# Will this change to a Trainium2 kernel pass its check?

The kernel runs 3 model parts in a row (vitl, musicgen, llama1b) on the 8 cores of one Trainium2 chip. It is written with Tile and Bass and kept as a source tree under src/, which a build step joins into one file. The check builds it, runs it in the instruction-level simulator with the race detector on, and compares the outputs with a reference. The source before the change passes.

## The change

~~~diff
--- a/src/common/stream.py
+++ b/src/common/stream.py
@@ -1,5 +1,5 @@
 RING = 24
-RUN = 256
+RUN = 1024
 class Stream:
     def __init__(self, core):
         self.core, self.next = core, 0
--- a/src/llama1b/down.py
+++ b/src/llama1b/down.py
@@ -1,24 +1,32 @@
 from src.common.ops import F, LEFT, QUAD, RIGHT, quarter
 from src.common.owner import COLS
 from src.llama1b.config import ROWS
-def down(k, p, c, groups):
-    nc, bank = k.nc, k.banks[c]
-    with k.section(f"llama_down{c}{groups[0]}") as s:
-        for m in (m for g in groups for m in (2 * g, 2 * g + 1)):
-            ins = nc.tensor.matmul(bank[0:ROWS, :], lhsT=p.hidT[m // 2][:, m % 2, :], rhs=p.down[m // 2][:, m % 2, 512 * c : 512 * c + 512], start=m == 0, stop=m == 7)
-        n = s.pe(ins)
-        s.until(s.pe, *(t[g] for g in groups for t in (p.hidT, p.down)))
+def down(k, p, groups, columns=(0, 1, 2, 3)):
+    nc = k.nc
+    with k.section(f"llama_down{groups[0]}{columns[0]}") as s:
+        for g in groups:
+            for m in (2 * g, 2 * g + 1):
+                for c in columns:
+                    ins = nc.tensor.matmul(k.banks[c][0:ROWS, :], lhsT=p.hidT[g][:, m % 2, :], rhs=p.down[g][:, m % 2, 512 * c : 512 * c + 512], start=m == 0, stop=m == 7)
+                    if m == 7:
+                        s.pe(ins)
         if groups[-1] < 3:
-            s.until(s.pe, bank)
+            s.pe(ins)
+        s.until(s.pe, *(t[g] for g in groups for t in (p.hidT, p.down)), *(k.banks[c] for c in columns))
+        if groups[-1] < 3:
             return
-        out, cols = p.send[c // 2], (LEFT, RIGHT)[c % 2]
-        if c % 2 == 0:
-            nc.scalar.wait_ge(s.pe.sem, n)
-            s.act(nc.scalar.activation(out=out[:, cols], in_=bank[0:ROWS, :], func=F.Copy))
-        else:
-            nc.vector.wait_ge(s.pe.sem, n)
-            s.dve(nc.vector.tensor_copy(out=out[:, cols], in_=bank[0:ROWS, :]))
-        s.until(s.act if c % 2 == 0 else s.dve, out, bank)
+        for i, c in enumerate(columns):
+            out, cols, n = p.send[c // 2], (LEFT, RIGHT)[c % 2], s.pe.n - len(columns) + 1 + i
+            if c % 2 == 0:
+                nc.scalar.wait_ge(s.pe.sem, n)
+                s.act(nc.scalar.activation(out=out[:, cols], in_=k.banks[c][0:ROWS, :], func=F.Copy))
+            else:
+                nc.vector.wait_ge(s.pe.sem, n)
+                s.dve(nc.vector.tensor_copy(out=out[:, cols], in_=k.banks[c][0:ROWS, :]))
+            s.ends(s.act if c % 2 == 0 else s.dve, k.banks[c])
+        for q in {c // 2 for c in columns}:
+            s.until(s.act, p.send[q])
+            s.until(s.dve, p.send[q])
 def own(k, p, q):
     nc, bank, top = k.nc, k.banks[2 * q], k.half[0].top
     with k.section(f"llama_own{q}") as s:
--- a/src/llama1b/gate.py
+++ b/src/llama1b/gate.py
@@ -5,8 +5,11 @@
     bank = k.banks[g]
     with k.section(f"llama_gate{g}") as s:
         for i, (w, m) in enumerate((w, m) for w in (p.gate, p.up) for m in (2 * g, 2 * g + 1)):
-            group(k, s, by_core(bank[:, ROWS * i : ROWS * i + ROWS]), [(w[j // 4][:, j % 4, 128 * m : 128 * m + 128], p.xT[:, :, j, :]) for j in range(8)])
-        s.until(s.pe, p.xT, *p.gate[0:2], *p.up[0:2], bank)
+            cols = slice(128 * m, 128 * m + 128)
+            merged = [(w[0][:, j, cols], p.xT[:, :, j, :]) for j in range(4)]
+            apart = [(w[1 + 2 * a][:, j, cols], by_core(p.xg[a][:, j, :])) for a in (0, 1) for j in range(4)]
+            group(k, s, by_core(bank[:, ROWS * i : ROWS * i + ROWS]), merged + apart)
+        s.until(s.pe, p.xT, *p.xg, *(w[i] for w in (p.gate, p.up) for i in (0, 1, 3)), bank)
 def hidden(k, p, g):
     nc, bank, act, dve = k.nc, k.banks[g], k.nc.scalar, k.nc.vector
     gate, up, mid = p.g[g % 2], p.u[g % 2], p.act[g % 2]
--- a/src/llama1b/merge.py
+++ b/src/llama1b/merge.py
@@ -22,7 +22,7 @@
 class Merging:
     def __init__(self, k, p):
         self.k, self.p = k, p
-        self.units = [(w, j, side) for t in (0, 4) for w in (p.gate, p.up) for side in (0, 1) for j in range(t, t + 4)]
+        self.units = [(w, j, side) for w in (p.gate, p.up) for j in range(4) for side in (0, 1)]
     def some(self, n, half):
         now, self.units = self.units[:n], self.units[n:]
         merge(self.k, self.p, now, self.k.half_banks(half))
--- a/src/llama1b/plan.py
+++ b/src/llama1b/plan.py
@@ -16,6 +16,7 @@
         self.odd = hid("odd", [128, ROWS])
         self.square, self.root = hid("square", [128, 8, ROWS]), hid("root", [ROWS, 2], F32)
         self.parts, self.scale = hid("parts", [ROWS, 2, ROWS]), hid("scale", [128, ROWS], F32)
+        self.xg = many(2, "xg", [128, 4, ROWS])
         self.diag = a.place("all", "l_diag", [128, 2, 8, 128], BF16, at=0)
         self.xT = a.place("hT", "l_xT", [128, 8, 8, 12], BF16, at=0)
         w = k.half[0]
--- a/src/llama1b/rows.py
+++ b/src/llama1b/rows.py
@@ -6,6 +6,14 @@
     spread(k, "llama_odd", w, w.top, k.consts.odd, p.odd)
 def by_core(ap):
     return ap.rearrange("p (r u) -> p r u", r=8)
+def gain(k, p):
+    with k.section("llama_gain") as s:
+        for a in (0, 1):
+            by_tile = k.first[f"g{a}"][:, 4:8].unsqueeze(2).unsqueeze(3).broadcast_to([128, 4, 8, 12])
+            s.dve(k.nc.vector.tensor_tensor(out=p.xg[a][:].rearrange("p j (r u) -> p j r u", r=8), in0=p.xT[:, :, 4:8, :].rearrange("p r j u -> p j r u"),
+                                            in1=by_tile, op=A.mult))
+            s.ends(s.dve, p.xg[a])
+        s.until(s.dve, p.xT, k.first.wide)
 def scale(k, p):
     nc, bank, r, eye = k.nc, k.banks[7], p.root, k.consts.ident[0:ROWS, 0:ROWS]
     with k.section("llama_scale") as s:
--- a/src/schedule.py
+++ b/src/schedule.py
@@ -44,7 +44,7 @@
     enter(k, v, m, l)
     out = vitl(k, v, m, l, merging)
     musicgen(k, v, m, l, merging, out)
-    llama1b(k, m, l, merging, outs)
+    llama1b(k, v, m, l, merging, outs)
 def enter(k, v, m, l):
     x, (first, second) = k.x, k.half
     vitl_enter.load(k, v)
@@ -53,7 +53,7 @@
     vitl_enter.load_biases(k, v)
     consts.build(k)
     mine, (early, _, _) = v.loads(), m.loads()
-    k.stream.pump(mine[:3], "vitl_load")
+    k.stream.pump(mine[:5], "vitl_load")
     consts.preload(k, F.Exp)
     vitl_enter.scales(k, v)
     k.first.spread(7)
@@ -63,29 +63,28 @@
     llama_merge.diagonals(k, l)
     consts.rest(k)
     v.cols.spread(6)
-    consts.fill(k, 9, 1, v.wk[:, 0:4, :])
+    consts.fill(k, 7, 1, v.wk[:, 0:4, :])
     vitl_enter.heads(k, v, 0)
     k.stream.pump(k.gains.loads(), "gain_load", behind=[first.hT])
-    k.stream.pump(mine[3:], "vitl_load3", behind=[second.hT])
-    k.stream.pump(early[:8], "mg_load")
+    k.stream.pump([*mine[5:], *early[:6]], "load0", behind=[second.hT])
     vitl_enter.heads(k, v, 1)
 def vitl(k, v, m, l, merging):
     x, (first, second) = k.x, k.half
     own = [vitl_own.attention(k, v, h) for h in (0, 1)]
     out = [vitl_own.result(k, v, h) for h in (0, 1)]
-    loads, (early, up, _) = l.loads(), m.loads()
+    loads, (early, _, _) = l.loads(), m.loads()
     vitl_attn.peaks(k, v, 0)
     consts.fill(k, 8, 4, v.wk[:, 0:4, :])
     vitl_attn.divide(k, v, 0)
     vitl_attn.turn(k, v, 0)
-    k.gains.spread(4)
     vitl_attn.weigh(k, v, 0)
     vitl_attn.project(k, v, 0)
     x.scatter_half(first)
     vitl_attn.peaks(k, v, 1)
     own[0].open()
+    k.gains.spread(3)
     fold.products(k, "vitl_fold", [vitl_mlp.products(v)], 3)
-    consts.fill(k, 4, 2)
+    consts.fill(k, 4, 2, v.wo[:, 0:512])
     vitl_attn.divide(k, v, 1)
     vitl_attn.turn(k, v, 1, (0,))
     own[0].sums()
@@ -105,9 +104,9 @@
     fold.products(k, "mg_fold", mg_prepare.products(m, "attn"), 3)
     fold.biases(k, "mg_fold_out", mg_prepare.products(m, "attn"), 3)
     own[1].open()
-    consts.fill(k, 6, 2)
+    consts.fill(k, 8, 2, v.wo[:, 0:512])
     vitl_mlp.up(k, v, 0, (0, 1, 2))
-    k.stream.pump([*early[8:], *loads[0:2], *up], "load1", behind=[first.hT])
+    k.stream.pump([*early[6:], *loads[0:2]], "load1", behind=[first.hT])
     own[1].sums()
     vitl_mlp.up(k, v, 0, (3,))
     own[1].scales()
@@ -123,21 +122,20 @@
     out[0].open()
     mg_prepare.source_flip(k, m)
     mg_prepare.scale(k, m, "wk", "g_a", range(4, 8))
-    merging.some(1, 0)
     mg_prepare.source(k, m)
     mg_prepare.scale(k, m, "wv", "g_a", range(4))
+    consts.fill(k, 4, 3, v.wo[:, 0:512])
     out[0].sums()
-    consts.fill(k, 3, 3)
+    consts.fill(k, 2, 3, v.wo[:, 0:512])
     out[0].scales()
-    vitl_mlp.up(k, v, 1, (0,))
+    consts.fill(k, 2, 3, v.wo[:, 0:512])
     out[0].normalize()
-    vitl_mlp.up(k, v, 1, (1,))
     out[0].leave()
     x.normed(first)
+    vitl_mlp.up(k, v, 1)
+    vitl_mlp.down(k, v, 1)
+    x.scatter_half(second)
     mg_prepare.scale(k, m, "wv", "g_a", range(4, 8))
-    vitl_mlp.up(k, v, 1, (2, 3))
-    vitl_mlp.down(k, v, 1)
-    x.scatter_half(second)
     consts.preload(k, F.Exp)
     return out[1]
 def musicgen(k, v, m, l, merging, out):
@@ -145,41 +143,40 @@
     own = [mg_own.attention(k, h, v.y[h]) for h in (0, 1)]
     cross = [mg_own.cross(k, h) for h in (0, 1)]
     result = mg_own.result(k, 0)
-    loads, (_, _, down) = l.loads(), m.loads()
+    loads, (_, up, down) = l.loads(), m.loads()
     mg_attn.heads(k, m, 0)
     k.stream.pump(loads[2:5], "load2", behind=[first.hT])
+    mg_attn.peaks(k, m, 0)
+    consts.fill(k, 5, 7)
+    mg_attn.divide(k, m, 0)
     out.open()
-    mg_attn.peaks(k, m, 0)
-    merging.some(2, 1)
-    mg_attn.divide(k, m, 0)
     out.sums()
     mg_attn.turn(k, m, 0)
     out.scales()
     mg_attn.weigh(k, m, 0)
     mg_attn.project(k, m, 0)
     x.scatter_half(first)
+    out.normalize()
+    out.leave()
+    x.normed(second)
     own[0].open()
     merging.some(3, 0)
-    out.normalize()
-    out.leave()
-    x.normed(second)
     fold.products(k, "mg_fold_c", mg_prepare.products(m, "cross"), 3)
     fold.biases(k, "mg_fold_c_out", mg_prepare.products(m, "cross"), 3)
     mg_prepare.scale(k, m, "cq", "g_c")
     own[0].sums()
-    consts.fill(k, 3, 3)
+    consts.fill(k, 2, 3)
     own[0].scales()
-    mg_attn.heads(k, m, 1, ("qk",))
+    consts.fill(k, 2, 3)
     own[0].normalize()
     own[0].leave()
     x.normed(first)
-    mg_attn.heads(k, m, 1, ("v",))
+    mg_attn.heads(k, m, 1)
     own[0].low()
     mg_attn.peaks(k, m, 1)
-    merging.some(4, 0)
     mg_attn.divide(k, m, 1)
     mg_cross.query(k, m, 0)
-    k.stream.pump([*loads[5:6], *down, *loads[6:7]], "load3", behind=[first.hT])
+    k.stream.pump([*up, *down, *loads[5:6]], "load3", behind=[first.hT])
     k.pool_after(first.hT)
     seen = x.gather(6, v.y[0], first.rows, hold=True)
     mg_attn.turn(k, m, 1)
@@ -193,18 +190,19 @@
     mg_cross.project(k, m, 0)
     x.scatter_half(first)
     cross[0].open()
-    merging.some(3, 0)
-    fold.products(k, "mg_fold_m", mg_prepare.products(m, "mlp"), 3)
-    fold.biases(k, "mg_fold_m_out", mg_prepare.products(m, "mlp"), 3)
-    mg_prepare.scale(k, m, "up", "g_m")
+    merging.some(4, 0)
     own[1].open()
     cross[0].sums()
-    own[1].sums()
+    fold.products(k, "mg_fold_m", mg_prepare.products(m, "mlp"), 3)
     cross[0].scales()
-    own[1].scales()
+    fold.biases(k, "mg_fold_m_out", mg_prepare.products(m, "mlp"), 3)
+    consts.fill(k, 2, 2)
     cross[0].normalize()
     cross[0].leave()
     x.normed(first)
+    own[1].sums()
+    mg_prepare.scale(k, m, "up", "g_m")
+    own[1].scales()
     own[1].normalize()
     own[1].leave()
     x.normed(second)
@@ -212,70 +210,71 @@
     own[1].low()
     merging.some(4, 0)
     consts.preload(k, F.Gelu_apprx_tanh)
-    consts.fill(k, 4, 3)
+    consts.fill(k, 3, 3)
     mg_mlp.up(k, m, 0)
-    k.stream.pump(loads[7:9], "load4", behind=[first.hT])
+    k.stream.pump(loads[6:8], "load4", behind=[first.hT])
     seen()
-    mg_cross.query(k, m, 1)
     mg_mlp.down(k, m, 0)
     x.scatter_half(first)
-    k.pool_after(first.recv[1])
-    x.gather(7, v.y[1], second.rows)
     result.open()
     consts.preload(k, F.Exp)
+    mg_cross.query(k, m, 1)
     mg_cross.peaks(k, m, 1)
-    merging.some(5, 0)
+    merging.some(3, 0)
     result.sums()
     llama_rows.leave(k, l)
     x.gather(4, l.odd, l.xT)
     mg_cross.divide(k, m, 1)
     mg_cross.turn(k, m, 1)
-    merging.some(6, 0)
+    merging.some(len(merging.units), 0)
     mg_cross.weigh(k, m, 1)
     mg_cross.project(k, m, 1)
     x.scatter_half(second)
-    cross[1].open()
-def llama1b(k, m, l, merging, outs):
+def llama1b(k, v, m, l, merging, outs):
     x, (first, second) = k.x, k.half
     loads, cross, result = l.loads(), mg_own.cross(k, 1), mg_own.result(k, 1)
+    llama_rows.gain(k, l)
     llama_gate.gate(k, l, 0)
-    k.stream.pump(loads[9:12], "load5", behind=[l.xT])
+    k.stream.pump(loads[8:12], "load5", behind=[l.xT])
     llama_rows.scale(k, l)
     llama_gate.gate(k, l, 1)
+    consts.preload(k, F.Silu)
+    llama_gate.hidden(k, l, 0)
+    cross.open()
+    llama_gate.gate(k, l, 2)
+    llama_gate.hidden(k, l, 1)
     cross.sums()
-    merging.some(len(merging.units), 1)
-    llama_gate.gate(k, l, 2)
+    llama_gate.gate(k, l, 3)
+    llama_gate.hidden(k, l, 2)
     cross.scales()
+    llama_gate.hidden(k, l, 3)
     cross.normalize()
-    llama_gate.gate(k, l, 3)
+    llama_down.down(k, l, (0, 1))
     cross.leave()
     x.normed(second)
-    consts.preload(k, F.Silu)
-    for g in range(4):
-        llama_gate.hidden(k, l, g)
+    seen = x.gather(7, v.y[1], second.rows, hold=True)
     cross.low()
     consts.preload(k, F.Gelu_apprx_tanh)
+    llama_down.down(k, l, (2,))
+    mg_mlp.up(k, m, 1)
+    llama_down.down(k, l, (3,))
+    for q in (0, 1):
+        x.scatter(q, l.send[q], l.recv[q])
+    mg_mlp.down(k, m, 1)
+    seen()
+    x.scatter_half(second)
     x.gather(6, first.top, first.rows1)
     for w in k.half:
         store_half(k, outs[0], w.h, w.rows)
-    for c in (0, 1):
-        llama_down.down(k, l, c, (0, 1, 2, 3))
-    x.scatter(0, l.send[0], l.recv[0])
-    mg_mlp.up(k, m, 1)
     store_half(k, outs[1], 0, first.rows1)
-    llama_down.down(k, l, 2, (0, 1, 2, 3))
-    mg_mlp.down(k, m, 1)
-    x.scatter_half(second)
     llama_down.own(k, l, 0)
     x.gather(4, l.y[0], l.all[0])
-    llama_down.down(k, l, 3, (0, 1, 2, 3))
-    x.scatter(1, l.send[1], l.recv[1])
+    llama_down.own(k, l, 1)
+    x.gather(5, l.y[1], l.all[1])
     store(k.nc.sync, outs[2][:, 0:1024], l.all[0], 12)
+    store(k.nc.scalar, outs[2][:, 1024:2048], l.all[1], 12)
     result.open()
     result.sums()
-    x.gather(5, second.top, second.rows1)
-    llama_down.own(k, l, 1)
-    x.gather(0, l.y[1], l.all[1])
+    x.gather(7, second.top, second.rows1)
     store_half(k, outs[1], 1, second.rows1)
-    store(k.nc.scalar, outs[2][:, 1024:2048], l.all[1], 12)
 
~~~

## Review

The change reorders src/schedule.py, adds the tile xg in plan.py, raises RUN in stream.py and rewrites down. How does src/llama1b/plan.py place its tiles, and where does the new xg fall among them?

~~~text
$ cat -n src/llama1b/plan.py | sed -n '1,35p'
1	from src.common.ops import BF16, F32
2	from src.common.stream import behind_own
3	from src.llama1b.config import ROWS
4	class Plan:
5	    def __init__(self, k):
6	        a, ins = k.arena, k.ins
7	        self.ins = {n.removeprefix("llama1b_"): ins[n] for n in ins if n.startswith("llama1b_")}
8	        pieces = lambda n, shape: [a.place(f"llama_{n}", f"llama_{n}{i}", shape, BF16, at=8192 * i) for i in range(4)]
9	        self.gate, self.up = pieces("gate", [128, 4, 1024]), pieces("up", [128, 4, 1024])
10	        self.down = pieces("down", [128, 2, 2048])
11	        hid = lambda name, shape, dtype=BF16: a.place("llama_hid", f"l_{name}", shape, dtype)
12	        many = lambda n, name, *spec: [hid(f"{name}{i}", *spec) for i in range(n)]
13	        self.hidT = many(4, "hidT", [128, 2, ROWS])
14	        self.g, self.u, self.act = (many(2, name, [128, 2, ROWS], F32) for name in ("g", "u", "act"))
15	        self.y = many(2, "y", [128, 256])
16	        self.odd = hid("odd", [128, ROWS])
17	        self.square, self.root = hid("square", [128, 8, ROWS]), hid("root", [ROWS, 2], F32)
18	        self.parts, self.scale = hid("parts", [ROWS, 2, ROWS]), hid("scale", [128, ROWS], F32)
19	        self.diag = a.place("all", "l_diag", [128, 2, 8, 128], BF16, at=0)
20	        self.xT = a.place("hT", "l_xT", [128, 8, 8, 12], BF16, at=0)
21	        w = k.half[0]
22	        self.send, self.recv = w.send, w.recv
23	        self.all = [a.place("all", f"l_all{q}", [128, 8, 256], BF16) for q in (0, 1)]
24	        g = self.ins["g_m"]
25	        self.gains = [("g0", g[0:1024]), ("g1", g[1024:2048])]
26	    def wide(self, name):
27	        w = self.ins[name]
28	        for half in (0, 1):
29	            rows = behind_own(w[1024 * half : 1024 * half + 1024, :])
30	            for q in (0, 2):
31	                yield rows[:, q : q + 2, :]
32	    def loads(self):
33	        rows = self.ins["w_down"][:, :].rearrange("(m p) e -> p m e", p=128)
34	        gate, up = (list(zip(t, self.wide(n))) for t, n in ((self.gate, "w_gate"), (self.up, "w_up")))
35	        return [w[i] for t in (0, 1) for w in (gate, up) for i in (t, t + 2)] + [(t, rows[:, 2 * i : 2 * i + 2, :]) for i, t in enumerate(self.down)]
~~~

plan.py places its tiles through k.arena, with xg last in llama_hid. How are offsets and sharing of tiles decided in src/common/arena.py?

~~~text
$ cat -n src/common/arena.py | sed -n '1,51p'
1	from src.common.ops import BF16, F32
2	SIZE = {BF16: 2, F32: 4}
3	BASE, END = 16512, 229344
4	KB = 1024
5	WEIGHTS = {
6	    "vitl_wq": 2 * KB, "vitl_wk": 2 * KB, "vitl_wv": 2 * KB, "vitl_wo": 2 * KB,
7	    "vitl_up": 8 * KB, "vitl_down": 8 * KB,
8	    "mg_wq": 2 * KB, "mg_wk": 2 * KB, "mg_wv": 2 * KB, "mg_wo": 2 * KB,
9	    "mg_cq": 2 * KB, "mg_ck": 1536, "mg_cv": 1536, "mg_co": 2 * KB,
10	    "mg_up": 8 * KB, "mg_down": 8 * KB,
11	    "llama_gate": 32 * KB, "llama_up": 32 * KB, "llama_down": 32 * KB,
12	}
13	WORK = {
14	    "all": 2 * 4 * KB,
15	    "hT": 2 * 3 * KB,
16	    "send": 4 * 2 * KB,
17	    "recv": 4 * 2 * KB,
18	    "probs": 4 * 1536,
19	    "flipT": 4 * 1536,
20	    "heads": 3840,
21	    "own": 2 * 2 * KB,
22	    "const": 7 * KB,
23	}
24	def _ends(start, sizes):
25	    out = {}
26	    for name, size in sizes.items():
27	        out[name] = (start, start + size)
28	        start += size
29	    return out, start
30	PLAN, _w = _ends(0, WEIGHTS)
31	_work, _top = _ends(_w, WORK)
32	PLAN |= _work
33	PLAN["vitl_entry"] = PLAN["llama_down"]
34	PLAN["vitl_y"] = PLAN["mg_ck"]
35	PLAN["vitl_rows"] = (PLAN["vitl_wq"][0], PLAN["vitl_wo"][1])
36	PLAN["mg_rows"] = (PLAN["mg_wq"][0], PLAN["mg_wo"][1])
37	PLAN["llama_hid"] = (PLAN["vitl_up"][0], PLAN["vitl_down"][1])
38	assert BASE + _top <= END, BASE + _top - END
39	class Arena:
40	    def __init__(self, nc):
41	        self.nc, self.used = nc, {}
42	    def place(self, region, name, shape, dtype, at=None):
43	        lo, hi = PLAN[region]
44	        size = SIZE[dtype]
45	        for n in shape[1:]:
46	            size *= n
47	        if at is None:
48	            at = self.used.get(region, 0)
49	            self.used[region] = at + (size + 31) // 32 * 32
50	        assert lo + at + size <= hi, (region, name, at, size, hi - lo)
51	        return self.nc.alloc_sbuf_tensor_at(name, list(shape), dtype, offset=BASE + lo + at)
~~~

plan.py places xg last in llama_hid, which arena.py aliases to vitl_up through vitl_down. The schedule is the file that the diff changes most. In which order do the sections stand before the change, from the imports into the vitl part?

~~~text
$ cat -n src/schedule.py | sed -n '1,80p'
1	from concourse import mybir
2	from src.common import consts, fold
3	from src.common.core import Core
4	from src.common.exchange import Exchange
5	from src.common.ops import F
6	from src.common.stream import LARGE, Stream
7	from src.common.vectors import Gains
8	from src.common.work import Half
9	from src.llama1b import down as llama_down
10	from src.llama1b import gate as llama_gate
11	from src.llama1b import merge as llama_merge
12	from src.llama1b import rows as llama_rows
13	from src.llama1b.plan import Plan as LlamaPlan
14	from src.musicgen import attn as mg_attn
15	from src.musicgen import cross as mg_cross
16	from src.musicgen import mlp as mg_mlp
17	from src.musicgen import own as mg_own
18	from src.musicgen import prepare as mg_prepare
19	from src.musicgen.plan import Plan as MgPlan
20	from src.vitl import attn as vitl_attn
21	from src.vitl import enter as vitl_enter
22	from src.vitl import mlp as vitl_mlp
23	from src.vitl import own as vitl_own
24	from src.vitl.plan import Plan as VitlPlan
25	E = mybir.EngineType
26	def store(engine, out, rows, n):
27	    for q in range(4):
28	        engine.dma_start(out=out[:, 256 * q : 256 * q + 256].rearrange("(r i) f -> i r f", i=n), in_=rows[32 * q : 32 * q + n, :, :])
29	def store_half(k, out, h, rows):
30	    store(k.nc.sync, out[192 * h : 192 * h + 192, :], rows, 24)
31	def run(tc, ins, outs):
32	    k = Core(tc, ins, outs)
33	    k.stream = Stream(k)
34	    k.half = [Half(k, h) for h in (0, 1)]
35	    v, m, l = VitlPlan(k), MgPlan(k), LlamaPlan(k)
36	    k.first, k.gains = Gains(k, "first", [*v.first, *l.gains]), Gains(k, "gains", [*v.gains, *m.gains])
37	    k.filler = m.wo[:, 0:512]
38	    k.x = Exchange(k, [l.xT, *l.all, *(t for w in k.half for t in (*w.recv, w.hT, w.rows, w.rows1))])
39	    with tc.manual_schedule(engines={E.Activation, E.DVE, E.Pool, E.SP}):
40	        stages(k, v, m, l, outs)
41	    k.x.close()
42	def stages(k, v, m, l, outs):
43	    merging = llama_merge.Merging(k, l)
44	    enter(k, v, m, l)
45	    out = vitl(k, v, m, l, merging)
46	    musicgen(k, v, m, l, merging, out)
47	    llama1b(k, m, l, merging, outs)
48	def enter(k, v, m, l):
49	    x, (first, second) = k.x, k.half
50	    vitl_enter.load(k, v)
51	    k.first.load(k.nc.scalar)
52	    v.cols.load(k.nc.scalar)
53	    vitl_enter.load_biases(k, v)
54	    consts.build(k)
55	    mine, (early, _, _) = v.loads(), m.loads()
56	    k.stream.pump(mine[:3], "vitl_load")
57	    consts.preload(k, F.Exp)
58	    vitl_enter.scales(k, v)
59	    k.first.spread(7)
60	    for w in k.half:
61	        vitl_enter.leave(k, v, w.h)
62	        x.normed(w)
63	    llama_merge.diagonals(k, l)
64	    consts.rest(k)
65	    v.cols.spread(6)
66	    consts.fill(k, 9, 1, v.wk[:, 0:4, :])
67	    vitl_enter.heads(k, v, 0)
68	    k.stream.pump(k.gains.loads(), "gain_load", behind=[first.hT])
69	    k.stream.pump(mine[3:], "vitl_load3", behind=[second.hT])
70	    k.stream.pump(early[:8], "mg_load")
71	    vitl_enter.heads(k, v, 1)
72	def vitl(k, v, m, l, merging):
73	    x, (first, second) = k.x, k.half
74	    own = [vitl_own.attention(k, v, h) for h in (0, 1)]
75	    out = [vitl_own.result(k, v, h) for h in (0, 1)]
76	    loads, (early, up, _) = l.loads(), m.loads()
77	    vitl_attn.peaks(k, v, 0)
78	    consts.fill(k, 8, 4, v.wk[:, 0:4, :])
79	    vitl_attn.divide(k, v, 0)
80	    vitl_attn.turn(k, v, 0)
~~~

plan.py gives send and recv of the first half to llama. Which banks do the steps in src/common/owner.py use, given that the diff shifts open, sums, scales, normalize, leave and low?

~~~text
$ cat -n src/common/owner.py | sed -n '1,80p'
1	from src.common.ops import A, F, QUAD, quarter
2	COLS = slice(0, 256)
3	def both(k, w):
4	    return [(k.consts.ident[:], w.top[:]), (k.consts.ident[:], w.low[:])]
5	class Own:
6	    def __init__(self, k, name, w, parts, out, norm=True):
7	        self.k, self.name, self.w, self.parts, self.out, self.norm = k, name, w, parts, out, norm
8	        self.bank, self.side = (k.banks.of(w.h, 0, i) for i in (0, 1))
9	    def section(self, step):
10	        return self.k.section(f"{self.name}_{step}")
11	    def open(self):
12	        k, c = self.k, self.k.consts
13	        with self.section("open") as s:
14	            for i, (lhsT, rows) in enumerate(self.parts):
15	                ins = k.nc.tensor.matmul(self.bank[:, COLS], lhsT=lhsT, rhs=rows, start=i == 0, stop=False)
16	            if self.norm:
17	                ins = k.nc.tensor.matmul(self.side[:, 0:2], lhsT=c.unit[:], rhs=c.eps[:, 0:2], start=True, stop=False)
18	            s.pe(ins)
19	            s.until(s.pe, self.bank, *k.tensors_of(*(x for pair in self.parts for x in pair)), *([self.side, c.unit, c.eps] if self.norm else []))
20	    def sums(self):
21	        k, nc, w, m, bank = self.k, self.k.nc, self.w, self.w.moments, self.bank
22	        with self.section("sums") as s:
23	            for t in (0, 1):
24	                for q in range(4):
25	                    ins = nc.tensor.matmul(bank[QUAD * q : QUAD * q + QUAD, COLS], lhsT=k.consts.sel[:, t, :], rhs=w.recv[t][:, quarter(q)],
26	                                           start=False, stop=t == 1)
27	            free = s.pe.sem, s.pe(ins)
28	            if self.norm:
29	                dve = s.dve
30	                nc.vector.wait_ge(*free)
31	                n = dve(nc.vector.bn_stats(out=m.raw[:, 0, :], in_=bank[:, COLS]))
32	                free = dve.sem, n
33	                nc.vector.wait_ge(dve.sem, n)
34	                n = dve(nc.vector.bn_aggr(out=m.mv[:], in_=m.raw[:, 0, :]))
35	                nc.vector.wait_ge(dve.sem, n)
36	                dve(nc.vector.scalar_tensor_tensor(out=m.mv[:, 1:2], in0=m.mv[:, 0:1], scalar=m.mv[:, 0:1], in1=m.mv[:, 1:2], op0=A.mult, op1=A.add))
37	                s.until(dve, m.raw, m.mv)
38	            nc.scalar.wait_ge(*free)
39	            s.act(nc.scalar.activation(out=self.out[:], in_=bank[:, COLS], func=F.Copy))
40	            s.until(s.act, self.out, bank)
41	            s.until(s.pe, *w.recv, k.consts.sel)
42	    def scales(self):
43	        k, nc, m, side = self.k, self.k.nc, self.w.moments, self.side
44	        with self.section("scales") as s:
45	            p = s.pe(nc.tensor.matmul(side[:, 0:2], lhsT=k.consts.avg[:], rhs=m.mv[:], start=False, stop=True))
46	            nc.vector.wait_ge(s.pe.sem, p)
47	            n = s.dve(nc.vector.tensor_copy(out=m.rs[:, 0:2], in_=side[:, 0:2]))
48	            nc.vector.wait_ge(s.dve.sem, n)
49	            s.dve(nc.vector.tensor_copy(out=m.mean[:], in_=m.rs[:, 0:1]))
50	            s.ends(s.dve, m.mean)
51	            n = s.dve(nc.vector.scalar_tensor_tensor(out=m.rs[:, 2:3], in0=m.rs[:, 0:1], scalar=m.rs[:, 0:1], in1=m.rs[:, 1:2],
52	                                                     op0=A.mult, op1=A.subtract, reverse1=True))
53	            nc.gpsimd.wait_ge(s.dve.sem, n)
54	            s.pool(nc.gpsimd.tensor_tensor(out=m.rs[:, 3:4], in0=m.rs[:, 2:3], in1=k.consts.power[:], op=A.pow))
55	            s.until(s.pe, m.mv, k.consts.avg)
56	            s.until(s.dve, side)
57	            s.until(s.pool, m.rs, k.consts.power)
58	    def normalize(self):
59	        nc, w, m = self.k.nc, self.w, self.w.moments
60	        with self.section("norm") as s:
61	            n = s.dve(nc.vector.tensor_scalar(out=w.centred[:], in0=self.bank[:, COLS], scalar1=m.mean[:], scalar2=None, op0=A.subtract))
62	            nc.vector.wait_ge(s.dve.sem, n)
63	            s.dve(nc.vector.tensor_scalar(out=w.yn[:], in0=w.centred[:], scalar1=m.rs[:, 3:4], scalar2=None, op0=A.mult))
64	            s.until(s.dve, w.yn, w.centred, m.mean, m.rs, self.bank)
65	    def leave(self):
66	        spread(self.k, f"{self.name}_leave", self.w, self.w.yn, self.k.consts.comp, self.w.yT)
67	    def low(self):
68	        w = self.w
69	        with self.section("low") as s:
70	            s.dve(self.k.nc.vector.tensor_tensor(out=w.low[:], in0=self.bank[:, COLS], in1=self.out[:], op=A.subtract))
71	            s.until(s.dve, w.low, self.out, self.bank)
72	def spread(k, name, w, rows, sel, out):
73	    nc, side = k.nc, k.banks.of(w.h, 0, 1)
74	    n = sel.shape[1]
75	    with k.section(name) as s:
76	        for e in (0, 1):
77	            ins = nc.tensor.matmul(side[:, 128 + n * e : 128 + n * e + n], lhsT=rows[:, e::2], rhs=sel[:], start=True, stop=True)
78	        nc.vector.wait_ge(s.pe.sem, s.pe(ins))
79	        s.dve(nc.vector.tensor_copy(out=out[:].rearrange("p (q e i) -> p e q i", q=4, e=2),
80	                                    in_=side[:, 128 : 128 + 2 * n].rearrange("p (e q i) -> p e q i", q=4, e=2)))
~~~

owner.py uses bank, banks.of(h, 0, 0), from open to low and side, banks.of(h, 0, 1), from open to leave, and new down keeps banks 0 to 3 open across sections. Hazards: bank sharing, xg bytes, sent tiles, early tiles used before their pump. Which numbers does banks.of give?

~~~text
$ cat -n src/common/banks.py | sed -n '1,12p'
1	from src.common.ops import BF16, F32
2	class Banks:
3	    def __init__(self, nc):
4	        self.t = [nc.alloc_psum_tensor(f"bank{i}", [128, 512], F32) for i in range(8)]
5	    def of(self, half, tile, i):
6	        return self.t[4 * half + 2 * tile + i]
7	    def half(self, half):
8	        return self.t[4 * half : 4 * half + 4]
9	    def __getitem__(self, i):
10	        return self.t[i]
11	def b16(bank):
12	    return bank[:].bitcast(BF16)
~~~

The diff changes gathers with indices 7, 5 and 0, adds a hold and drops a pool_after. How does src/common/exchange.py allot semaphores by that index, and what does hold defer?

~~~text
$ cat -n src/common/exchange.py | sed -n '1,26p'
1	GROUP = [list(range(8))]
2	SLOTS = 8
3	class Exchange:
4	    def __init__(self, core, outs):
5	        self.core = core
6	        self.guard = core.tc.collective(replica_groups=GROUP, sems=SLOTS, shared_outs=[o[:] for o in outs])
7	        self.cc = self.guard.__enter__()
8	    def close(self):
9	        self.guard.__exit__(None, None, None)
10	    def _arrives(self, slot, inc, out):
11	        self.cc.wait_inc(self.cc.sems[slot], inc, acquire=[out[:]])
12	    def scatter(self, slot, part, out, rows=12):
13	        inc = self.cc.remote_dma_broadcast_einops(
14	            out[:], part[:], remote_sem=self.cc.sems[slot], rearrange="R (S i) f -> S (R i) f", sizes={"i": rows})
15	        self._arrives(slot, inc, out)
16	    def gather(self, slot, part, out, hold=False):
17	        flat = out[:].rearrange("p r j i -> p r (j i)") if len(out.shape) == 4 else out[:]
18	        inc = self.cc.remote_dma_broadcast_einops(flat, part[:], remote_sem=self.cc.sems[slot], repeat="R p f -> S p R f")
19	        if hold:
20	            return lambda: self.cc.wait_inc(self.cc.sems[slot], inc, acquire=[out[:]], block_collective=True)
21	        self._arrives(slot, inc, out)
22	    def scatter_half(self, w, tiles=(0, 1)):
23	        for t in tiles:
24	            self.scatter(2 * w.h + t, w.send[t], w.recv[t])
25	    def normed(self, w):
26	        self.gather(4 + w.h, w.yT, w.hT)
~~~

The first-half send, recv and top tiles serve llama as well, and merging takes half_banks. What do merge, Merging and diagonals read and write?

~~~text
$ cat -n src/llama1b/merge.py | sed -n '1,28p'
1	from src.common.ops import F, LEFT, RIGHT
2	def diagonals(k, p):
3	    with k.section("llama_diag") as s:
4	        for a in (0, 1):
5	            for j in range(8):
6	                s.act(k.nc.scalar.activation(out=p.diag[:, a, j, :], in_=k.consts.ident[:], func=F.Copy, scale=k.first[f"g{a}"][:, j : j + 1]))
7	        s.until(s.act, p.diag, k.consts.ident, k.first.wide)
8	def merge(k, p, units, banks):
9	    nc = k.nc
10	    with k.section("llama_merge") as s:
11	        for i, (w, j, side) in enumerate(units):
12	            cols, upper, lower = (LEFT, RIGHT)[side], w[j // 4], w[2 + j // 4]
13	            bank = banks[i % len(banks)]
14	            if i >= len(banks):
15	                nc.tensor.wait_ge(s.act.sem, i + 1 - len(banks))
16	            for a, rows in enumerate((upper, lower)):
17	                ins = nc.tensor.matmul(bank[:], lhsT=p.diag[:, a, j, :], rhs=rows[:, j % 4, cols], start=a == 0, stop=a == 1)
18	            nc.scalar.wait_ge(s.pe.sem, s.pe(ins))
19	            s.act(nc.scalar.activation(out=upper[:, j % 4, cols], in_=bank[:], func=F.Copy))
20	        s.until(s.pe, p.diag, *k.tensors_of(*(w[2 + j // 4] for w, j, _ in units)))
21	        s.until(s.act, *k.tensors_of(*(w[j // 4] for w, j, _ in units)), *banks[: len(units)])
22	class Merging:
23	    def __init__(self, k, p):
24	        self.k, self.p = k, p
25	        self.units = [(w, j, side) for t in (0, 4) for w in (p.gate, p.up) for side in (0, 1) for j in range(t, t + 4)]
26	    def some(self, n, half):
27	        now, self.units = self.units[:n], self.units[n:]
28	        merge(self.k, self.p, now, self.k.half_banks(half))
~~~

The diff pumps early[:6] rather than early[:8] before the folds, and moves up from load1 into load3, beside down. What does src/musicgen/plan.py put in loads, in which order and regions?

~~~text
$ cat -n src/musicgen/plan.py | sed -n '1,27p'
1	from src.common.ops import BF16, F32
2	from src.common.stream import behind_own
3	class Plan:
4	    def __init__(self, k):
5	        a, ins = k.arena, k.ins
6	        self.ins = {n.removeprefix("musicgen_"): ins[n] for n in ins if n.startswith("musicgen_")}
7	        self.wq, self.wk, self.wv, self.cq = (a.place(f"mg_{n}", f"mg_{n}", [128, 8, 128], BF16) for n in ("wq", "wk", "wv", "cq"))
8	        self.ck, self.cv = (a.place(f"mg_{n}", f"mg_{n}", [128, 6, 128], BF16) for n in ("ck", "cv"))
9	        self.wo, self.co = (a.place(f"mg_{n}", f"mg_{n}", [128, 1024], BF16) for n in ("wo", "co"))
10	        self.up = a.place("mg_up", "mg_up", [128, 8, 512], BF16)
11	        self.down = a.place("mg_down", "mg_down", [128, 4, 1024], BF16)
12	        self.mem = a.place("vitl_entry", "mem", [128, 768], BF16)
13	        self.memT = a.place("vitl_entry", "memT", [128, 6, 128], BF16)
14	        self.kT = a.place("heads", "mem_kT", [128, 128], BF16)
15	        self.v = a.place("heads", "mem_v", [128, 128], BF16)
16	        self.bias = a.place("const", "mg_bias", [128, 3], F32)
17	        self.cbias = a.place("const", "mg_cbias", [128, 1], F32)
18	        self.ubias = a.place("const", "mg_ubias", [128, 4], F32)
19	        self.zero = a.place("const", "mg_zero", [128, 1], F32)
20	        self.gains = [(n, self.ins[n][:]) for n in ("g_a", "b_a", "g_c", "b_c", "g_m", "b_m")]
21	    def loads(self):
22	        i = self.ins
23	        t = lambda n: behind_own(i[n][:, :])
24	        source = lambda n: i[n][:, :].rearrange("(p j) e -> p j e", j=6)
25	        first = [(self.mem, i["mem"][:, :]), (self.ck, source("w_ck")), (self.cv, source("w_cv")),
26	                 (self.wq, t("w_q")), (self.wk, t("w_k")), (self.wv, t("w_v")), (self.wo, i["w_o"][:, :]), (self.cq, t("w_cq")), (self.co, i["w_co"][:, :])]
27	        return first, [(self.up, t("w_up"))], [(self.down, i["w_down"][:, :].rearrange("(m p) e -> p m e", p=128))]
~~~

The diff moves several prepare calls. Which tiles do products, scale, source and source_flip in src/musicgen/prepare.py read, and are those among the first six early loads?

~~~text
$ cat -n src/musicgen/prepare.py | sed -n '1,28p'
1	from src.common.banks import b16
2	from src.common import fold
3	from src.common.ops import F, group
4	def source_flip(k, p):
5	    nc, bank = k.nc, k.banks[2]
6	    with k.section("mg_source_flip") as s:
7	        b = b16(bank)
8	        for j in range(6):
9	            ins = nc.tensor.transpose(b[:, 128 * j : 128 * j + 128], p.mem[:, j::6], k.consts.ident[:])
10	        nc.scalar.wait_ge(s.pe.sem, s.pe(ins))
11	        s.act(nc.scalar.activation(out=p.memT[:].rearrange("p j t -> p (j t)"), in_=b[:, 0:768], func=F.Copy))
12	        s.until(s.pe, p.mem, k.consts.ident)
13	        s.until(s.act, p.memT, bank)
14	def source(k, p):
15	    nc, bank = k.nc, k.banks[2]
16	    with k.section("mg_source") as s:
17	        group(k, s, bank[:, 0:128], [(p.ck[:, j, :], p.memT[:, j, :]) for j in range(6)])
18	        n = group(k, s, bank[:, 128:256], [(p.memT[:, j, :], p.cv[:, j, :]) for j in range(6)])
19	        nc.vector.wait_ge(s.pe.sem, n)
20	        s.dve(nc.vector.tensor_copy(out=p.kT[:], in_=bank[:, 0:128]))
21	        s.dve(nc.vector.tensor_copy(out=p.v[:], in_=bank[:, 128:256]))
22	        s.dve(nc.vector.memset(p.zero[:], 0.0))
23	        s.until(s.pe, p.memT, p.ck, p.cv)
24	        s.until(s.dve, p.kT, p.v, p.zero, bank)
25	def products(p, name):
26	    return {"attn": [([p.wq, p.wk, p.wv], "b_a", p.bias, None)], "cross": [([p.cq], "b_c", p.cbias, None)], "mlp": [([p.up], "b_m", p.ubias, None)]}[name]
27	def scale(k, p, name, gain, tiles=range(8)):
28	    fold.scale(k, f"mg_scale_{name}", [getattr(p, name)], gain, tiles)
~~~

The plan shows early[:6] ends at wv, which closes the mg_fold reads, and fills before load1 use v.wk or v.wo. The change puts y[1] on slot 5, last used by x.normed(second), whose consumer is likely mg_mlp.up. Which engine in src/musicgen/mlp.py reads hT, and which banks does up use beside banks 0 to 3?

~~~text
$ cat -n src/musicgen/mlp.py | sed -n '1,16p'
1	from src.common.mlp import down_half, up_half
2	from src.common.ops import F
3	def up(k, p, h, tiles=range(4)):
4	    w, nc = k.half[h], k.nc
5	    with k.section(f"mg_up{h}{tiles[0]}") as s:
6	        def act(s, w, m, bank):
7	            nc.scalar.wait_ge(s.pe.sem, s.pe.n)
8	            s.act(nc.scalar.activation(out=w.hidT[:, m, :], in_=bank, func=F.Gelu_apprx_tanh, bias=p.ubias[:, m : m + 1], scale=1.0))
9	        up_half(k, s, w, p.up, act, tiles)
10	        s.ends(s.act, w.hidT)
11	        s.until(s.pe, p.up, w.hT)
12	        s.until(s.act, p.ubias, *(k.banks.half(h)[m] for m in tiles))
13	def down(k, p, h, tiles=(0, 1)):
14	    w = k.half[h]
15	    with k.section(f"mg_down{h}") as s:
16	        down_half(k, s, w, p.down, tiles)
~~~

mg_up's Act reads come before down(3)'s Act copies, so slot 5 is ordered. gate.py's old body is visible in the diff alone. What does hidden in src/llama1b/gate.py read and end with, and does it free bank g before the new down writes banks 0 to 3?

~~~text
$ cat -n src/llama1b/gate.py | sed -n '1,21p'
1	from src.common.ops import A, F, group
2	from src.llama1b.config import ROWS
3	from src.llama1b.rows import by_core
4	def gate(k, p, g):
5	    bank = k.banks[g]
6	    with k.section(f"llama_gate{g}") as s:
7	        for i, (w, m) in enumerate((w, m) for w in (p.gate, p.up) for m in (2 * g, 2 * g + 1)):
8	            group(k, s, by_core(bank[:, ROWS * i : ROWS * i + ROWS]), [(w[j // 4][:, j % 4, 128 * m : 128 * m + 128], p.xT[:, :, j, :]) for j in range(8)])
9	        s.until(s.pe, p.xT, *p.gate[0:2], *p.up[0:2], bank)
10	def hidden(k, p, g):
11	    nc, bank, act, dve = k.nc, k.banks[g], k.nc.scalar, k.nc.vector
12	    gate, up, mid = p.g[g % 2], p.u[g % 2], p.act[g % 2]
13	    r = p.scale[:].unsqueeze(1).broadcast_to([128, 2, ROWS])
14	    view = lambda i: bank[:, 2 * ROWS * i : 2 * ROWS * i + 2 * ROWS].rearrange("p (m t) -> p m t", m=2)
15	    with k.section(f"llama_hidden{g}") as s:
16	        act.wait_ge(s.dve.sem, s.dve(dve.tensor_tensor(out=gate[:], in0=view(0), in1=r, op=A.mult)))
17	        n = s.act(act.activation(out=mid[:], in_=gate[:], func=F.Silu))
18	        dve.wait_ge(s.dve.sem, s.dve(dve.tensor_tensor(out=up[:], in0=view(1), in1=r, op=A.mult)))
19	        dve.wait_ge(s.act.sem, n)
20	        s.dve(dve.tensor_tensor(out=p.hidT[g][:], in0=up[:], in1=mid[:], op=A.mult))
21	        s.until(s.dve, p.scale, gate, up, mid, p.hidT[g], bank)
~~~

hidden frees bank g through DVE, and the moved owners use banks 0, 1, 4, 5 while fills use 1, 2, 3, 4, 7. Two points remain: has a tensor been ended on two engines before, and does vitl up default its tiles?

~~~text
$ grep -rnE 'rest\(|def up|def down|\.send|send\[|ends\(|broadcast_to|def own|centred' src
src/vitl/mlp.py:13:def up(k, p, h, tiles=range(4)):
src/vitl/mlp.py:23:        s.ends(s.dve, w.hidT)
src/vitl/mlp.py:27:def down(k, p, h, tiles=(0, 1)):
src/vitl/enter.py:35:        s.pool(nc.gpsimd.tensor_tensor(out=rs[:, 6:8], in0=rs[:, 4:6], in1=c.power[0:ROWS, :].broadcast_to([ROWS, 2]), op=A.pow))
src/vitl/enter.py:42:    wide = lambda name: k.first[name].unsqueeze(2).broadcast_to([128, 8, OWN])
src/vitl/enter.py:51:        gain = k.first["g_a"].rearrange("p (q e) -> p e q", e=2).unsqueeze(3).broadcast_to([128, 2, 4, OWN])
src/musicgen/mlp.py:3:def up(k, p, h, tiles=range(4)):
src/musicgen/mlp.py:10:        s.ends(s.act, w.hidT)
src/musicgen/mlp.py:13:def down(k, p, h, tiles=(0, 1)):
src/schedule.py:64:    consts.rest(k)
src/schedule.py:263:    x.scatter(0, l.send[0], l.recv[0])
src/schedule.py:272:    x.scatter(1, l.send[1], l.recv[1])
src/common/mix.py:21:            s.ends(s.act if t == 0 or w.h else s.dve, w.flipT[t], bank_of(k, w, t))
src/common/mix.py:62:    s.act(nc.scalar.activation(out=w.send[t][:, LEFT], in_=left[0:TILE, :], func=F.Copy))
src/common/mix.py:64:    s.dve(nc.vector.tensor_copy(out=w.send[t][:, RIGHT], in_=right[0:TILE, :]))
src/common/mix.py:65:    s.ends(s.act, w.send[t], left)
src/common/mix.py:66:    s.ends(s.dve, w.send[t], right)
src/common/owner.py:50:            s.ends(s.dve, m.mean)
src/common/owner.py:61:            n = s.dve(nc.vector.tensor_scalar(out=w.centred[:], in0=self.bank[:, COLS], scalar1=m.mean[:], scalar2=None, op0=A.subtract))
src/common/owner.py:63:            s.dve(nc.vector.tensor_scalar(out=w.yn[:], in0=w.centred[:], scalar1=m.rs[:, 3:4], scalar2=None, op0=A.mult))
src/common/owner.py:64:            s.until(s.dve, w.yn, w.centred, m.mean, m.rs, self.bank)
src/common/arena.py:24:def _ends(start, sizes):
src/common/arena.py:30:PLAN, _w = _ends(0, WEIGHTS)
src/common/arena.py:31:_work, _top = _ends(_w, WORK)
src/common/work.py:7:        self.send, self.recv = tiles("send", "send"), tiles("recv", "recv")
src/common/work.py:23:        self.centred = place("send", f"centred{h}", [128, 256], F32, at=4096 * h)
src/common/core.py:23:    def ends(self, count, *tensors):
src/common/core.py:27:    def rest(self, *tensors):
src/common/mlp.py:3:def up_half(k, s, w, weight, act, tiles):
src/common/mlp.py:8:def down_half(k, s, w, weight, tiles):
src/common/project.py:16:            s.ends(s.dve, w.hC)
src/common/consts.py:48:        s.dve(v.tensor_copy(out=c.avg4[:].rearrange("p (i q) -> p i q", q=4), in_=c.row4[:].unsqueeze(2).broadcast_to([4 * OWN, OWN, 4])))
src/common/consts.py:49:        s.rest(c.ident, c.power, c.unit, c.eps, c.dummy, c.perm, c.avg4, c.row4)
src/common/consts.py:50:def rest(k):
src/common/consts.py:74:        s.dve(v.tensor_copy(out=c.bias[:].rearrange("p (q i) -> p q i", q=4)[:, :, 0:OWN], in_=c.ident[0:4, 0:4].unsqueeze(2).broadcast_to([4, 4, OWN])))
src/common/consts.py:78:        s.dve(v.tensor_copy(out=c.avg[:, QUAD:128].rearrange("p (q i) -> p q i", q=3), in_=c.avg[:, 0:QUAD].unsqueeze(1).broadcast_to([128, 3, QUAD])))
src/common/consts.py:84:        s.rest(k.consts.dummy)
src/common/fold.py:24:            s.ends(s.dve, out)
src/common/fold.py:31:            s.ends(s.dve, w)
src/common/exchange.py:24:            self.scatter(2 * w.h + t, w.send[t], w.recv[t])
(47 lines in all)
~~~

The grep answered both: mix.py lines 65 and 66 end send on Act and DVE, and vitl/mlp.py line 13 defaults tiles to range(4). That a bank named under PE and another engine works stays unproved, as does free PE reordering. Does the changed kernel pass?

## Verdict

1. The change merges only gate and up tiles 0, adds xg, splits down by groups, moves loads, fills and gathers, and reassigns slots.
2. Bytes: xg is placed last in llama_hid (plan.py), which arena.py line 37 aliases to vitl_up through vitl_down, whose use ends in the vitl stage. Closed.
3. Gain: w[1] and w[3] meet xg[0] and xg[1], matching the diag factors of merge.py lines 16 and 17. Closed.
4. Loads: early[:6] ends at wv, enough for mg_fold; fills before load1 read v.wk or v.wo. Closed.
5. Banks: Own holds 0, 1 or 4, 5 (owner.py line 8); hidden frees bank g on DVE; mg_mlp.up(1) uses banks.half(1), apart from down's banks 0 to 3. Closed.
6. Slot 7 is used twice: seen() stands before scatter_half(second), which result.sums needs before the second gather. Closed.
7. Slot 5 weighs most: y[1] follows normed(second). The Gelu reads on Act in mg_up follow PE's hT read and, with Act in manual order, precede down(3)'s Act copies into send, hence every peer's own(1). Closed if that order holds.
8. Open, weighed small: done events naming a bank twice, load0's wait on second.hT against the next slot 5 gather, DMA limits at RUN 1024, and the rounding of xg. All likely harmless.

Forecast: passes.

## The check

~~~text
tile_stack_vitl_musicgen_llama1b.py: 37 modules, 1418 lines
Relative error of output 0 in the simulator: 3.860e-03
Relative error of output 1 in the simulator: 5.912e-03
Relative error of output 2 in the simulator: 6.884e-03
1 passed
~~~

## What the pass rests on

The run answered yes: all three outputs pass. Slot 7 serves two gathers in the changed llama1b, so seen() on Pool between them is the candidate. Which of lib's lines name SemaphoreRace?

~~~text
$ grep -rnE SemaphoreRace lib/concourse
(library or docs, not printed)
~~~

The same candidate needs its surroundings in the changed source. Which lines of src/schedule.py now hold, announce or reuse slot 7, and what stands between them?

~~~text
$ grep -rnE 'seen|gather\(|scatter|x\.normed|store' src/schedule.py
26:def store(engine, out, rows, n):
29:def store_half(k, out, h, rows):
30:    store(k.nc.sync, out[192 * h : 192 * h + 192, :], rows, 24)
62:        x.normed(w)
82:    x.scatter_half(first)
98:    x.normed(first)
100:    x.scatter_half(second)
118:    x.scatter_half(first)
120:    x.normed(second)
134:    x.normed(first)
137:    x.scatter_half(second)
158:    x.scatter_half(first)
161:    x.normed(second)
173:    x.normed(first)
181:    seen = x.gather(6, v.y[0], first.rows, hold=True)
187:    x.scatter_half(second)
191:    x.scatter_half(first)
202:    x.normed(first)
208:    x.normed(second)
216:    seen()
218:    x.scatter_half(first)
226:    x.gather(4, l.odd, l.xT)
232:    x.scatter_half(second)
254:    x.normed(second)
255:    seen = x.gather(7, v.y[1], second.rows, hold=True)
262:        x.scatter(q, l.send[q], l.recv[q])
264:    seen()
265:    x.scatter_half(second)
266:    x.gather(6, first.top, first.rows1)
268:        store_half(k, outs[0], w.h, w.rows)
269:    store_half(k, outs[1], 0, first.rows1)
271:    x.gather(4, l.y[0], l.all[0])
273:    x.gather(5, l.y[1], l.all[1])
274:    store(k.nc.sync, outs[2][:, 0:1024], l.all[0], 12)
275:    store(k.nc.scalar, outs[2][:, 1024:2048], l.all[1], 12)
278:    x.gather(7, second.top, second.rows1)
279:    store_half(k, outs[1], 1, second.rows1)
~~~

The lib lines name SemaphoreRace but do not show how it is judged; schedule.py shows slot 7 used at lines 255 and 278 with seen() at 264 before scatter_half at 265. If the first gather's arrivals are only a marker, does the check report a race on slot 7?

The executed Pool wait seen() at line 264 holds each core's scatter_half(second) at line 265 until its first slot 7 gather has arrived. A peer's second slot 7 gather at line 278 follows result.sums, which needs that scatter from every core, so no second increment can meet the first wait. With an ordinary marker, the wait for second.rows falls likely to the SP store at line 268, which nothing orders before a peer's second gather, so the kernel should fail with a semaphore race.

~~~diff
--- a/src/schedule.py
+++ b/src/schedule.py
@@ -252,7 +252,7 @@
     llama_down.down(k, l, (0, 1))
     cross.leave()
     x.normed(second)
-    seen = x.gather(7, v.y[1], second.rows, hold=True)
+    x.gather(7, v.y[1], second.rows)
     cross.low()
     consts.preload(k, F.Gelu_apprx_tanh)
     llama_down.down(k, l, (2,))
@@ -261,7 +261,6 @@
     for q in (0, 1):
         x.scatter(q, l.send[q], l.recv[q])
     mg_mlp.down(k, m, 1)
-    seen()
     x.scatter_half(second)
     x.gather(6, first.top, first.rows1)
     for w in k.half:
~~~

The build should succeed and the run should stop with SemaphoreRace on the collective semaphore of slot 7, where the SP wait for second.rows is likely not ordered with a peer's increment from the second gather.

~~~text
tile_stack_vitl_musicgen_llama1b.py: 37 modules, 1417 lines
E   concourse.bass_interp.WorkerRaceCondition: Worker process crashed during simulation: 1 (exit code 1), 2 (exit code 1), 3 (exit code 1), 4 (exit code 1), 5 (exit code 1), 6 (exit code 1), 7 (exit code 1), 8 (exit code 1)
E   Worker 1 raised bass_rust.SemaphoreRace: core 7 (I-3076) increments semaphore 172:collective_7_88 from 18 to 20 and is ordered neither after SP (I-7453)'s wait for it >= 16 nor after core 0 (I-2882) (incremented it to 2), core 2 (I-2882) (incremented it to 4), core 4 (I-2882) (incremented it to 6), core 5 (I-2882) (incremented it to 8), core 1 (I-2882) (incremented it to 10), core 3 (I-2882) (incremented it to 12), core 7 (I-2882) (incremented it to 14), core 6 (I-2882) (incremented it to 16), which that wait counted: on hardware it may land first and be what that wait saw instead.
E   (The other workers' errors are in this exception's `raised`, and on stderr.)
1 failed
~~~

## Why

In the changed src/schedule.py two gathers use slot 7: v.y[1] into second.rows at line 255 and second.top at line 278. seen() at line 264, in src/common/exchange.py a wait with block_collective=True, stands before scatter_half(second), which fills second.recv; sums in src/common/owner.py reads recv, and result.sums stands before line 278. With the hold and seen() removed, the check raised SemaphoreRace: core 7's increment of collective_7_88 from 18 to 20 was not ordered after SP's wait for at least 16. The runs do not isolate the slot 5 order, the bank use or the placement of xg. Before the change on slot 6, and in the passing version on slots 6 and 7, each held gather's seen() preceded the scatter_half feeding the slot's next gather; without it on slot 7, the check failed.

Read before the verdict: src/llama1b/plan.py:1-35, src/common/arena.py:1-51, src/schedule.py:1-80, src/common/owner.py:1-80, src/common/banks.py:1-12, src/common/exchange.py:1-26, src/llama1b/merge.py:1-28, src/musicgen/plan.py:1-27, src/musicgen/prepare.py:1-28, src/musicgen/mlp.py:1-16, src/llama1b/gate.py:1-21.
